# Will this change to a Trainium2 kernel pass its check?

The kernel runs 3 model parts in a row (dinov, qwen, clip) on the 8 cores of one Trainium2 chip. It is written with Tile and Bass and kept as a source tree under src/, which a build step joins into one file. The check builds it, runs it in the instruction-level simulator with the race detector on, and compares the outputs with a reference. The source before the change passes.

## The change

~~~diff
--- a/src/clip/ffn.py
+++ b/src/clip/ffn.py
@@ -9,6 +9,11 @@
     bias = k.col("b_up", l)
     groups = tile_groups(n)
     event = {groups[-1][0]: ("used_up", l, ch.name), groups[-2][0]: ("hid", l, ch.name)}
+    def gate(at, cols, z, t):
+        yield Cost(("dve", dve(cols, 0.1)), side=True, rank=5, sets=event.get(at))
+        out = hid[:, at : at + cols // n, :].rearrange("p f n -> p (f n)")
+        k.planner.mark = twice_gated(nc, out, t, z)
+    gates = ()
     for at, count in groups:
         for i in range(count):
             yield Cost(("pe", mm(n, MT)), bank=None if i else "mm", keep=not i, needs=[arrival, ("w_up", l)], rank=5)
@@ -19,17 +24,16 @@
                 ps = k.bank("mm", [P, count, n], F32)
             cols = slice((at + i) * P, (at + i + 1) * P)
             sums(nc, ps[:, i, :], [(w[m][:, cols], h[:, :, m, :]) for m in range(MT)])
+        yield from gates
         cols = count * n
-        yield Cost(
-            ("dve", dve(cols, 0.1)), ("act", act(cols, 0.25)), ("dve", dve(cols, 0.1)), side=True, free=True,
-            hold=0, rank=5, sets=event.get(at),
-        )
+        yield Cost(("dve", dve(cols, 0.1)), ("act", act(cols, 0.25)), side=True, free=True, hold=0, rank=5)
         z = k.tile("up_z", [P, 512], F32)[:, :cols]
         t = k.tile("tanh", [P, 512], F32)[:, :cols]
         z3 = z.rearrange("p (f n) -> p f n", f=count)
         nc.vector.tensor_tensor(z3, ps[:], spread(bias[:, at : at + count], 2, n), op=ALU.add)
         tanh(nc, t, z, 1.702)
-        k.planner.mark = twice_gated(nc, hid[:, at : at + count, :].rearrange("p f n -> p (f n)"), t, z)
+        gates = gate(at, cols, z, t)
+    yield from gates
 def ffn_down(k, ch, l):
     nc, n = k.nc, ch.n
     late = tile_groups(n)[-1][0]
--- a/src/common/planner.py
+++ b/src/common/planner.py
@@ -15,7 +15,7 @@
 def dve(n, fixed=0.09):
     return fixed + 0.00104 * n
 class ArrayClock:
-    WINDOW, LOW, HIGH, SLOW = 3.4, 1.3, 2.4, 1.0
+    WINDOW, LOW, HIGH, SLOW = 3.4, 1.3, 2.4, 1.65
     def __init__(self):
         self.busy, self.end, self.warm = self.WINDOW, 0.0, True
     def run(self, start, cost):
~~~

## Review

The diff moves the gate multiply of each group in src/clip/ffn.py into a later step, behind the next group's matmuls or, for the last group, after the loop, so tiles up_z and tanh live longer. What does the whole file hold around the hunk, and who reads hid, z and t afterwards?

~~~text
$ cat -n src/clip/ffn.py | sed -n '1,70p'
1	from src.clip.attention import grouped, partials
2	from src.clip.config import FT, MT, tile_groups
3	from src.common.matmul import copy_out, spread, sums
4	from src.common.names import ALU, BF16, F32, P
5	from src.common.planner import Cost, act, dve, mm
6	from src.common.softmax import tanh, twice_gated
7	def ffn_up(k, ch, l, arrival):
8	    nc, n = k.nc, ch.n
9	    bias = k.col("b_up", l)
10	    groups = tile_groups(n)
11	    event = {groups[-1][0]: ("used_up", l, ch.name), groups[-2][0]: ("hid", l, ch.name)}
12	    for at, count in groups:
13	        for i in range(count):
14	            yield Cost(("pe", mm(n, MT)), bank=None if i else "mm", keep=not i, needs=[arrival, ("w_up", l)], rank=5)
15	            if not i:
16	                if not at:
17	                    h, w = k.t[f"hm_{ch.name}"], k.weights["w_up", l]
18	                    hid = k.keep(f"hid_{ch.name}", [P, FT, n], BF16, f"hid_{ch.name}")
19	                ps = k.bank("mm", [P, count, n], F32)
20	            cols = slice((at + i) * P, (at + i + 1) * P)
21	            sums(nc, ps[:, i, :], [(w[m][:, cols], h[:, :, m, :]) for m in range(MT)])
22	        cols = count * n
23	        yield Cost(
24	            ("dve", dve(cols, 0.1)), ("act", act(cols, 0.25)), ("dve", dve(cols, 0.1)), side=True, free=True,
25	            hold=0, rank=5, sets=event.get(at),
26	        )
27	        z = k.tile("up_z", [P, 512], F32)[:, :cols]
28	        t = k.tile("tanh", [P, 512], F32)[:, :cols]
29	        z3 = z.rearrange("p (f n) -> p f n", f=count)
30	        nc.vector.tensor_tensor(z3, ps[:], spread(bias[:, at : at + count], 2, n), op=ALU.add)
31	        tanh(nc, t, z, 1.702)
32	        k.planner.mark = twice_gated(nc, hid[:, at : at + count, :].rearrange("p f n -> p (f n)"), t, z)
33	def ffn_down(k, ch, l):
34	    nc, n = k.nc, ch.n
35	    late = tile_groups(n)[-1][0]
36	    for g, (at, count) in enumerate(tile_groups(n)):
37	        passes = [(0, late), (late, FT)] if not g else [(0, FT)]
38	        for lo, hi in passes:
39	            for i in range(count):
40	                first = not i and not lo
41	                yield Cost(
42	                    ("pe", mm(n, hi - lo)), join=not i and lo > 0, bank="mm" if first else None, keep=first,
43	                    needs=[("w_down", l)] + ([("hid", l, ch.name)] if not at and first else []), rank=5,
44	                )
45	                if first:
46	                    if not at:
47	                        hid, part, w = k.t[f"hid_{ch.name}"], partials(k, ch), k.weights["w_down", l]
48	                    ps = k.bank("mm", [P, count, n], F32)
49	                cols = slice((at + i) * P, (at + i + 1) * P)
50	                sums(
51	                    nc, ps[:, i, :], [(w[f][:, cols], hid[:, f, :]) for f in range(lo, hi)],
52	                    first=lo == 0 and (len(passes) == 1 or not i), last=hi == FT, skip_group_check=len(passes) > 1,
53	                )
54	        last = {"sets": ("used_down", l, ch.name)} if at + count == MT else {}
55	        yield Cost(("act", act(count * n)), side=True, free=True, rank=5, **last)
56	        k.planner.mark = copy_out(nc.scalar, *grouped(ps, part, at, count), scale=0.5)
~~~

src/clip/ffn.py lines 11, 25 and 43 show that the events used_up and hid ride on the gate step and that ffn_down needs hid in line 43. Following those names and the tiles up_z and tanh from the hunk: where are the events, tiles and generators used or sized across src?

~~~text
$ grep -rnE 'used_up|"hid|hid_|ffn_up|ffn_down|up_z|"tanh"|SLOW|twice_gated|tile_groups' src
src/qwen/config.py:28:        for name in ("h1", "qT", "mix", "h2", "hid", "h1in", "h2in", "orecv", "yin", "split"):
src/qwen/ffn.py:6:from src.common.softmax import tanh, twice_gated
src/qwen/ffn.py:24:    hid = k.tile("hid", [P, FT, CT], BF16, f"hid{l}_{ch}")
src/qwen/ffn.py:43:            twice_gated(nc, th[:n], th[:n], ps)
src/qwen/ffn.py:133:    hid = k.hid[ch] = k.tile("hid", [P, FT, CT], BF16, f"hid{l}_{ch}")
src/qwen/ffn.py:148:            out.mark(twice_gated(nc, th[:n], th[:n], gate))
src/common/softmax.py:46:def twice_gated(nc, out, t, x):
src/common/planner.py:18:    WINDOW, LOW, HIGH, SLOW = 3.4, 1.3, 2.4, 1.0
src/common/planner.py:24:        took = cost if self.warm else cost * self.SLOW
src/clip/stages.py:7:from src.clip.ffn import ffn_down, ffn_up
src/clip/stages.py:53:        yield from ffn_up(k, ch, l, ("hm", l, name))
src/clip/stages.py:54:        yield from ffn_down(k, ch, l)
src/clip/stages.py:79:    yield Cost(("pool", 0.0), needs=[("used_up", 0, CHUNKS[0].name)], rank=9)
src/clip/stages.py:81:        needs = [(("used_up", "used_down")[i // 2], 0, CHUNKS[i % 2].name)]
src/clip/config.py:28:def tile_groups(n, count=MT):
src/clip/plan.py:20:    at = p.row(at, "last:rest", hid_a=2560)
src/clip/plan.py:32:    p.row("qwen.sm", "start:rest", up_z=(2048, 2), tanh=(2048, 2), vown_b=640)
src/clip/plan.py:36:        "qwen.wgate2", "start:rest", **landing, part_b=2560, hid_b=2560, hid_c=1280, ln_x=(640, 2), ln_c=(1280, 2),
src/clip/attention.py:1:from src.clip.config import CHUNKS, HD, MASKED, MT, QK_SCALE, tile_groups
src/clip/attention.py:132:    for at, count in tile_groups(n):
src/clip/ffn.py:2:from src.clip.config import FT, MT, tile_groups
src/clip/ffn.py:6:from src.common.softmax import tanh, twice_gated
src/clip/ffn.py:7:def ffn_up(k, ch, l, arrival):
src/clip/ffn.py:10:    groups = tile_groups(n)
src/clip/ffn.py:11:    event = {groups[-1][0]: ("used_up", l, ch.name), groups[-2][0]: ("hid", l, ch.name)}
src/clip/ffn.py:18:                    hid = k.keep(f"hid_{ch.name}", [P, FT, n], BF16, f"hid_{ch.name}")
src/clip/ffn.py:27:        z = k.tile("up_z", [P, 512], F32)[:, :cols]
src/clip/ffn.py:28:        t = k.tile("tanh", [P, 512], F32)[:, :cols]
src/clip/ffn.py:32:        k.planner.mark = twice_gated(nc, hid[:, at : at + count, :].rearrange("p f n -> p (f n)"), t, z)
src/clip/ffn.py:33:def ffn_down(k, ch, l):
src/clip/ffn.py:35:    late = tile_groups(n)[-1][0]
src/clip/ffn.py:36:    for g, (at, count) in enumerate(tile_groups(n)):
src/clip/ffn.py:43:                    needs=[("w_down", l)] + ([("hid", l, ch.name)] if not at and first else []), rank=5,
src/clip/ffn.py:47:                        hid, part, w = k.t[f"hid_{ch.name}"], partials(k, ch), k.weights["w_down", l]
src/clip/qkv.py:20:    hv = k.keep(f"hv_{ch.name}", [P, MT, ch.n], BF16, f"hid_{ch.name}")
src/dinov/down.py:11:    hid = k.hid if half == 0 else k.hid_got
src/dinov/plan.py:29:        "late", "oproj:second", hid=(2304, 4), hid_got=(2304, 4), x2h=6912, rows0=1024, rows1=1024, rows2=512, rows3=512,
src/dinov/gate_up.py:13:    k.hid, k.hid_got = ([k.tile(n, [P, 2, FPS, TL], BF16, f"{n}{i}") for i in parts] for n in ("hid", "hid_got"))
src/dinov/gate_up.py:15:    k.exchange.open(Block([k.h2all, *k.hid_got, k.x2h], G + len(parts) + 1))
src/dinov/gate_up.py:55:        k.exchange.swap((k.hid_got[f // FPS][:], k.hid[f // FPS][:]))
~~~

The grep shows up_z=(2048, 2) and tanh=(2048, 2) in src/clip/plan.py line 32 with vown_b in one row, and used_up read by src/clip/stages.py lines 79-81. Hazards now: slot overlap through the longer lives, events set early or late, and side order. Which bytes do the rows near line 32 give?

~~~text
$ cat -n src/clip/plan.py | sed -n '1,60p'
1	from src.common.arena import Plan
2	def plan(before):
3	    p = Plan("clip", before)
4	    named = lambda size, bases, ch: {f"{base}_{ch}": size for base in bases}
5	    own = ("q", "kown", "mix")
6	    norm = {name: (32, 2) for name in ("fn_mv", "fn_rstd")}
7	    p.row(
8	        "kept", "last:rest", pick128=64, pick64=32, first_raw=64, first_cols=96, vec_rows0=256, vec_rows1=256,
9	        vec_rows2=256, vec0=160, vec1=160, vec2=320, b_k4=32, x_a=1280, koth0_a=768, voth0_a=640, fn_stats=(96, 2),
10	        **norm, part_a=2560,
11	    )
12	    p.row("qwen.x0", "start:rest", x_b=1280, x_c=640, part_c=1280, **named(768, own[:2], "b"), kown_c=384)
13	    p.row("qwen.wgate1", "tail:rest", probs=(1280, 7), **named(768, own, "a"), vown_a=640)
14	    p.row("qwen.wk", "last:rest", w_k=6400, w_v=6400, mask_run=2560, w_q=7680)
15	    at = p.row("qwen.wgate0", "tail:rest", pt=(2048, 2))
16	    others = {"koth0_b": 768, "voth0_b": 640} | {f"{x}1_{ch}": n for ch in "ab" for x, n in (("koth", 768), ("voth", 640))}
17	    p.row(at, "start:rest", **others, koth0_c=384, koth1_c=384, v_tail0=640, v_tail1=640, mix_b=768)
18	    p.row("late", "start", xn_b=2560, xn_c=2560)
19	    at = p.row("late", "rest", w_down=(2560, 10))
20	    at = p.row(at, "last:rest", hid_a=2560)
21	    p.row(at, "tail:rest", smask=(2560, 4))
22	    p.row("qwen.h2all", "start:rest", yall=15360)
23	    p.row("qwen.orecv", "last:rest", recva_a=1920)
24	    at = p.row("qwen.wo0", "last:rest", w_o=(2560, 3))
25	    at = p.row(at, "last:start", rows_a=2560, rows_b=2560, rows_c=2560)
26	    at = p.row(at, "last:tail", xn_a=2560)
27	    p.row(at, "tail:rest", rowmax=(32, 8))
28	    p.row("rows_a", "rest", y_a=2560, y_b=2560, y_c=2560)
29	    p.row("xn_a", "rest", x_out=(640, 3))
30	    at = p.row("qwen.wd0", "tail:rest", w_up=(2560, 10))
31	    p.row(at, "start:rest", q_c=384, mix_c=384)
32	    p.row("qwen.sm", "start:rest", up_z=(2048, 2), tanh=(2048, 2), vown_b=640)
33	    landing = {f"{x}{w}_{ch}": n for ch, h, r in (("a", 2560, 1920), ("b", 2560, 1920), ("c", 1280, 960)) for w in "am"
34	               for x, n in (("h", h), ("recv", r)) if (x, w, ch) != ("recv", "a", "a")}
35	    p.row(
36	        "qwen.wgate2", "start:rest", **landing, part_b=2560, hid_b=2560, hid_c=1280, ln_x=(640, 2), ln_c=(1280, 2),
37	        ln_sq=(640, 2), ln_var=(128, 2), rs_y=(128, 2), rs_r=(128, 2), rs_p=(128, 2), ln_cg=(1280, 2),
38	    )
39	    p.banks(0, "last:rest", t=(1, 2))
40	    p.banks(2, "tail:rest", mm=(1, 3), s=(1, 2))
41	    return p
~~~

src/clip/stages.py lines 53-54 chain ffn_up to ffn_down and lines 79-81 need used_up and used_down, as the earlier grep printed. How often do the chunks' generators run ffn_up?

~~~text
$ cat -n src/clip/stages.py | sed -n '1,80p'
1	import itertools
2	from src.clip.attention import attend, project_out
3	from src.clip.config import CHUNKS, Clip, DIM, LAYERS, PSUM_BUFS
4	from src.clip.exchanges import (
5	    RINGS, RINGS_KV, all_gather, first_block, open_block, scatter_partials, send_cost, swap,
6	)
7	from src.clip.ffn import ffn_down, ffn_up
8	from src.clip.loads import first_loads, weight_stream
9	from src.clip.norm import add_bias, layer_norm, reduce_partials
10	from src.clip.output import finish
11	from src.clip.qkv import line_up, make_attention_tiles, project_k, project_q, project_v, zero_rows
12	from src.clip.start import beside_last, first_norm, first_residual, spread_first_gains, spread_vectors, token_rows
13	from src.common.driver import pieces
14	from src.common.names import BF16, P
15	from src.common.planner import Cost, Planner
16	from src.common.rows import Handover
17	BLOCK = 8
18	PRIORITY = {"w": (-1,) * 100, "v": (9,)}
19	def ready(k, ch):
20	    yield from line_up(k, ch, 0)
21	    yield from first_residual(k, ch)
22	    yield from add_bias(k, ch, 0, "b_o")
23	def chunk_stream(k, ch):
24	    name = ch.name
25	    first = ch is CHUNKS[0]
26	    if not first:
27	        yield from first_norm(k, ch)
28	    yield Cost(("pool", 0.3), rank=2)
29	    make_attention_tiles(k, ch)
30	    zero_rows(k, ch)
31	    for l in range(LAYERS):
32	        if l:
33	            yield from line_up(k, ch, l)
34	        yield from project_k(k, ch, l)
35	        yield send_cost(("k", l, name), ch, RINGS_KV)
36	        swap(k, ch, l, "k")
37	        if not (l or first):
38	            yield from ready(k, ch)
39	        yield from project_v(k, ch, l)
40	        yield send_cost(("v", l, name), ch, RINGS_KV)
41	        swap(k, ch, l, "v")
42	        yield from project_q(k, ch, l)
43	        yield from attend(k, ch, l)
44	        yield from project_out(k, ch, l)
45	        yield send_cost(("po", l, name), ch, RINGS)
46	        scatter_partials(k, ch, l, "a")
47	        yield from reduce_partials(k, ch, "a", ("po", l, name))
48	        yield Cost(("pool", 0.0), needs=[("landed",)])
49	        yield from layer_norm(k, ch, l, 1)
50	        yield send_cost(("hm", l, name), ch, RINGS)
51	        all_gather(k, ch, "m")
52	        yield from add_bias(k, ch, l, "b_down")
53	        yield from ffn_up(k, ch, l, ("hm", l, name))
54	        yield from ffn_down(k, ch, l)
55	        yield send_cost(("pd", l, name), ch, RINGS)
56	        scatter_partials(k, ch, l, "m")
57	        yield from reduce_partials(k, ch, "m", ("pd", l, name))
58	        if l + 1 < LAYERS:
59	            yield from layer_norm(k, ch, l + 1, 0)
60	            yield send_cost(("ha", l + 1, name), ch, RINGS)
61	            all_gather(k, ch, "a")
62	            yield from add_bias(k, ch, l + 1, "b_o")
63	            yield Cost(("pool", 0.0), needs=[("ha", l + 1, name)])
64	    yield from finish(k, ch)
65	def ahead(*parts):
66	    k = Clip(*parts)
67	    k.planner = Planner(PSUM_BUFS, PRIORITY, BLOCK)
68	    rows = [k.keep(f"rows_{ch.name}", [P, DIM], BF16) for ch in CHUNKS]
69	    return k, Handover(k.inbound, [rows[:2], rows[1:]], token_rows(k)), first_block(k)
70	def beside(k):
71	    beside_last(k)
72	    k.stream.plan(first_loads(k))
73	def early(k, outbound):
74	    outbound.arrive(0)
75	    spread_first_gains(k)
76	    ch = CHUNKS[0]
77	    yield from pieces(itertools.chain(spread_vectors(k, 1), first_norm(k, ch), ready(k, ch)), at_once=2)
78	def forward(k, image):
79	    yield Cost(("pool", 0.0), needs=[("used_up", 0, CHUNKS[0].name)], rank=9)
80	    for i, piece in enumerate(image.pieces(4, "image", k.exchange)):
~~~

src/clip/plan.py line 32 gives up_z and tanh two slots each, while line 53 of src/clip/stages.py runs ffn_up once per chunk and layer, and the names a, b and c appear in the plan; the chunks' interleaving was not in lines 1-80. From the hunk's planner.mark: who reads mark in the planner file?

~~~text
$ grep -rnE '\.mark\b|CHUNKS\b|def |PSUM_BUFS|BUFS' src/common/planner.py
4:    def __init__(
11:def mm(n, count=1):
13:def act(n, fixed=0.17):
15:def dve(n, fixed=0.09):
19:    def __init__(self):
21:    def run(self, start, cost):
31:    def __init__(self, name, gen, order, index):
35:    def take_cost(self):
43:    def __init__(self, banks, priority, block):
49:        self.mark = None
50:    def due(self):
53:    def spawn(self, name, gen, index=0):
55:    def choose(self):
80:    def advance(self, s):
104:        self.marks.append((t, self.mark))
~~~

The diff also edits src/common/planner.py at SLOW, and the step fields side, free, hold and sets and the planner's own mark are read there. How does the planner pick the next stream?

~~~text
$ cat -n src/common/planner.py | sed -n '1,80p'
1	import math
2	from src.common.driver import Driver, Stream
3	class Cost:
4	    def __init__(
5	        self, *ops, join=False, side=False, bank=None, banks=1, hold=None, keep=False, free=False,
6	        needs=(), sets=None, lag=0.0, rank=5,
7	    ):
8	        self.ops, self.join, self.side, self.hold = ops, join, side, hold
9	        self.bank, self.banks, self.keep, self.free = bank, banks, keep, free
10	        self.needs, self.sets, self.lag, self.rank = needs, sets, lag, rank
11	def mm(n, count=1):
12	    return count * (n / 2000 + 0.0025)
13	def act(n, fixed=0.17):
14	    return fixed + 0.00083 * n
15	def dve(n, fixed=0.09):
16	    return fixed + 0.00104 * n
17	class ArrayClock:
18	    WINDOW, LOW, HIGH, SLOW = 3.4, 1.3, 2.4, 1.0
19	    def __init__(self):
20	        self.busy, self.end, self.warm = self.WINDOW, 0.0, True
21	    def run(self, start, cost):
22	        self.busy *= math.exp(-(start - self.end) / self.WINDOW)
23	        self.warm = self.warm and self.busy >= self.LOW
24	        took = cost if self.warm else cost * self.SLOW
25	        left = math.exp(-took / self.WINDOW)
26	        self.busy = round(self.busy * left + self.WINDOW * (1 - left), 9)
27	        self.warm = self.warm or self.busy > self.HIGH
28	        self.end = start + took
29	        return took
30	class Steps(Stream):
31	    def __init__(self, name, gen, order, index):
32	        super().__init__(gen, order, 0.0)
33	        self.name, self.done, self.holding, self.index = name, 0.0, [], index
34	        self.take_cost()
35	    def take_cost(self):
36	        self.cost = next(self.gen, None)
37	        self.needs = () if self.cost is None else self.cost.needs
38	NEVER = 1e9
39	HOP = 0.08
40	EAGER = 0.3
41	SLACK = 0.1
42	class Planner(Driver):
43	    def __init__(self, banks, priority, block):
44	        super().__init__()
45	        self.clock = dict.fromkeys(("pe", "act", "dve", "pool", "dma", "ring"), 0.0)
46	        self.banks = {tag: [[0.0] for _ in range(n)] for tag, n in banks.items()}
47	        self.array, self.priority, self.block = ArrayClock(), priority, block
48	        self.marks = [(0.0, None)]
49	        self.mark = None
50	    def due(self):
51	        marks = [(end, ins) for end, ins in self.marks if ins is not None and end <= self.now]
52	        return max(marks, key=lambda m: m[0])[1] if marks else None
53	    def spawn(self, name, gen, index=0):
54	        self.streams.append(Steps(name, gen, len(self.streams), index))
55	    def choose(self):
56	        self.streams = [s for s in self.streams if s.cost is not None]
57	        options = []
58	        for s in self.streams:
59	            c, at = s.cost, self.since(s)
60	            if at is None:
61	                continue
62	            if c.join or c.side:
63	                at = max(at, s.done + HOP)
64	            if not c.side:
65	                at = max(at, self.clock[c.ops[0][0]])
66	            if c.bank:
67	                at = max(at, *(cell[0] for cell in self.banks[c.bank][: c.banks]))
68	            if at < NEVER:
69	                tuned = self.priority.get(s.name, ())
70	                i = s.index // self.block
71	                rank = tuned[i] if i < len(tuned) else c.rank
72	                eager = EAGER if rank <= 2 and c.ops[0][0] != "pe" else 0.0
73	                options.append((at - eager, rank, s.rank, s, at))
74	        assert options or not self.streams, [(s.name, s.needs) for s in self.streams]
75	        if options:
76	            first = min(o[0] for o in options)
77	            near = [o for o in options if o[0] <= first + SLACK]
78	            *_, s, self.now = min(near, key=lambda o: (o[1], o[0], o[2]))
79	            return s
80	    def advance(self, s):
~~~

src/common/planner.py lines 55-79 show that a side step starts no sooner than s.done plus HOP of its own stream, and that rank and time choose among the streams. Continuing in that file: how does advance set banks, events and marks?

~~~text
$ cat -n src/common/planner.py | sed -n '80,135p'
80	    def advance(self, s):
81	        c, t, held = s.cost, self.now, NEVER
82	        if c.sets and c.sets[0] in ("k", "po", "hm", "pd", "out") : print("PLAN", c.sets, round(self.now, 1))
83	        for i, (engine, cost) in enumerate(c.ops):
84	            t = max(t + (HOP if i else 0), self.clock[engine])
85	            t += self.array.run(t, cost) if engine == "pe" else cost
86	            self.clock[engine] = t
87	            if i == (len(c.ops) - 1 if c.hold is None else c.hold):
88	                held = t
89	        if c.bank:
90	            taken = [[NEVER if c.keep else held] for _ in range(c.banks)]
91	            self.banks[c.bank] = self.banks[c.bank][c.banks :] + taken
92	            s.holding += taken if c.keep else []
93	        if c.free:
94	            for cell in s.holding:
95	                cell[0] = held
96	            s.holding = []
97	        if not c.side:
98	            s.at = self.now
99	        s.done = max(s.done, t)
100	        if c.sets:
101	            self.events[c.sets] = t + c.lag
102	        s.take_cost()
103	        s.index += 1
104	        self.marks.append((t, self.mark))
~~~

src/clip/plan.py line 32 places up_z, tanh and vown_b through Plan.row, imported from src/common/arena.py in line 1. How does the arena place each tile and the two slots?

~~~text
$ cat -n src/common/arena.py | sed -n '1,80p'
1	import math
2	from concourse import mybir
3	from src.common.names import F32, P
4	STAGES = (
5	    "ln1", "attend", "oproj", "gates", "gates2", "down",
6	    "second",
7	    "chains", "passes", "last",
8	    "tail",
9	    "start", "rest",
10	)
11	BANK_BYTES = 2048
12	SIZES = {
13	    "shared": 1600,
14	    "kept": 12544,
15	    "small": 1376,
16	    "early": 12288,
17	    "queue": 36864,
18	    "late": 38656,
19	    "wide": 72640,
20	    "right": 36864,
21	}
22	AREAS, END = {}, 0
23	for _name, _size in SIZES.items():
24	    AREAS[_name] = END
25	    END += _size
26	class Slot:
27	    def __init__(self, start, size, bufs, life):
28	        first, _, last = life.partition(":")
29	        self.start, self.size, self.bufs, self.end = start, size, bufs, start + size * bufs
30	        self.first, self.last = STAGES.index(first), STAGES.index(last or first)
31	    def meets(self, other):
32	        bytes_meet = self.start < other.end and other.start < self.end
33	        return bytes_meet and self.first <= other.last and other.first <= self.last
34	class Plan:
35	    def __init__(self, layer, before=()):
36	        self.layer, self.sbuf, self.psum = layer, {}, {}
37	        self.places = dict(AREAS)
38	        for plan in before:
39	            self.places |= {f"{plan.layer}.{name}": slot.start for name, slot in plan.sbuf.items()}
40	            self.places |= {f"{plan.layer}.{name}.end": slot.end for name, slot in plan.sbuf.items()}
41	    def row(self, at, life, **slots):
42	        return self._row(self.sbuf, self.places.get(at, at), life, slots)
43	    def banks(self, at, life, **slots):
44	        return self._row(self.psum, at, life, slots)
45	    def _row(self, space, at, life, slots):
46	        for name, size in slots.items():
47	            assert name not in space, f"{self.layer}: slot {name} is planned twice"
48	            size, bufs = size if isinstance(size, tuple) else (size, 1)
49	            slot = Slot(at, size, bufs, life)
50	            if name != "_":
51	                space[name] = slot
52	                self.places[name] = slot.start
53	            at = slot.end
54	        return at
55	def check(plans, space, end):
56	    slots = [(f"{p.layer}.{name}", s) for p in plans for name, s in getattr(p, space).items()]
57	    for i, (name, s) in enumerate(slots):
58	        assert s.end <= end, f"{space}: {name} ends at {s.end}, behind {end}"
59	        for other, o in slots[:i]:
60	            assert not s.meets(o), f"{space}: {name} ({s.start}-{s.end}) and {other} ({o.start}-{o.end}) meet"
61	class Tiles:
62	    def __init__(self, arena, plan):
63	        self.arena, self.plan = arena, plan
64	    def _tile(self, pool, space, unit, slot, shape, dtype, name):
65	        s = space[slot]
66	        size = math.prod(shape[1:]) * mybir.dt.size(dtype)
67	        assert shape[0] <= P and size <= s.size * unit, f"{self.plan.layer}.{slot}: {shape} needs {size} bytes"
68	        tag = f"{self.plan.layer}_{slot}"
69	        return pool.tile(shape, dtype, name=name or tag, tag=tag, bufs=s.bufs, offset=s.start * unit)
70	    def tile(self, slot, shape, dtype, name=None):
71	        return self._tile(self.arena.sbuf, self.plan.sbuf, 1, slot, shape, dtype, name)
72	    def bank(self, slot, shape, dtype, name=None):
73	        return self._tile(self.arena.psum, self.plan.psum, BANK_BYTES, slot, shape, dtype, name)
74	    def whole(self, slot, dtype=F32, name=None):
75	        return self.bank(slot, [P, BANK_BYTES // mybir.dt.size(dtype)], dtype, name)
76	class Arena:
77	    def __init__(self, tc, stack, plans):
78	        check(plans, "sbuf", END)
79	        check(plans, "psum", 8)
80	        self.sbuf = stack.enter_context(tc.sbuf_pool(name="sbuf", bufs=1, reuse_waits="tile"))
~~~

From reuse_waits="tile" in line 80 of src/common/arena.py: where do the libraries decide what a new tile in an occupied slot waits for?

~~~text
$ grep -rnE 'reuse_waits|released|stale|still in use|evict' lib/concourse/tile.py
(library or docs, not printed)
~~~

The grep in tile.py pointed only to lines 751 and 2724, neither about reuse_waits. Where under lib/concourse is reuse_waits read?

~~~text
$ grep -rnE 'reuse_waits|def (_?release|rotate|_alloc_slot|allocate_tile)|older tile|still (live|held|referenced)|after (its|it was) releas|released (tile|slot)|has been released' lib/concourse
(library or docs, not printed)
~~~

From ("w_up", l) in src/clip/ffn.py line 14 and weight_stream in src/clip/stages.py line 8: what lets w_up arrive, and how does mark reach the loads?

~~~text
$ cat -n src/clip/loads.py | sed -n '1,60p'
1	from src.clip.config import CHUNKS, DIM, HD, LAYERS, MT, QKV
2	from src.common.names import P
3	from src.common.planner import Cost
4	from src.common.stream import by_partition, by_tile, in_parts, onto, weight
5	Q4, K4_COPY = 256, 320
6	def projection(k, name, l, src, window):
7	    shape = [P, MT, QKV + (HD if name == "w_q" else 0)]
8	    return weight(k, (name, l), name, shape, lambda t: in_parts(t[:, :, 0:QKV], src, 5), window)
9	def first_loads(k):
10	    names = ("w_k", "w_v", "w_q")
11	    return {("g", 1, 1, 1): [projection(k, n, 0, by_partition(k.ins[n][0]), 2) for n in names] + output(k, 0, 2)}
12	def output(k, l, window):
13	    k.weights["w_o", l] = k.w_o
14	    rows = lambda m: slice(0, HD if m == 2 else P)
15	    src = lambda m: k.ins["w_o"][l, m * P : m * P + rows(m).stop, :]
16	    return [onto(w, [(w[rows(m), :], src(m))], window) for m, w in enumerate(k.w_o)]
17	RATE = {1: 0.10, 2: 0.17}
18	DEPTH = {"qkv": (None, 1), "o": (2, 1), "up": (2, 1), "down": (2, 2)}
19	def used(name, l):
20	    return [(f"used_{name}", l, ch.name) for ch in CHUNKS] if l >= 0 else []
21	def weight_stream(k, chores):
22	    issue = lambda load: k.stream.issue(load, k.planner.due())
23	    for l in range(LAYERS):
24	        depth = DEPTH["qkv"][l]
25	        for i, name in enumerate(("w_k", "w_v", "w_q") if l else ()):
26	            needs = [] if i else used("qkv", l - 1)
27	            yield Cost(("dma", 0.82 / RATE[depth]), needs=needs, sets=(name, l), lag=2.0)
28	            issue(projection(k, name, l, by_tile(k.ins[name][l]), depth))
29	        if l:
30	            depth = DEPTH["o"][l]
31	            yield Cost(("dma", 0.82 / RATE[depth]), needs=used("o", l - 1), sets=("w_o", l), lag=2.0)
32	            for load in output(k, l, depth):
33	                issue(load)
34	        for name in ("up", "down"):
35	            depth, src = DEPTH[name][l], by_tile(k.ins[f"w_{name}"][l])
36	            for m in range(MT):
37	                last = {"sets": (f"w_{name}", l), "lag": 2.0} if m == MT - 1 else {}
38	                needs = [] if m else used(name, l - 1) or [("landed",)]
39	                if name == "down" and not l and not m:
40	                    needs = [("normed", ch.name) for ch in CHUNKS[1:]]
41	                yield Cost(("dma", 0.33 / RATE[depth]), needs=needs, **last)
42	                issue(weight(k, (f"w_{name}", l), f"w_{name}", [P, DIM], lambda t: [(t[:], src[:, m, :])], depth))
43	        for chore in chores if l else ():
44	            yield Cost(("dma", 0.5 / RATE[2]), needs=[("image",)])
45	            chore(k.planner.due())
~~~

src/clip/loads.py lines 36-42 release w_up for a layer by one event after its last of MT loads, so waiting chunks may enter ffn_up together; issue passes planner.due() to the stream. From src/clip/stages.py lines 23 and 78: in which order are the chunk streams spawned, and can a later chunk lead an earlier one?

~~~text
$ cat -n src/clip/stages.py | sed -n '78,130p'
78	def forward(k, image):
79	    yield Cost(("pool", 0.0), needs=[("used_up", 0, CHUNKS[0].name)], rank=9)
80	    for i, piece in enumerate(image.pieces(4, "image", k.exchange)):
81	        needs = [(("used_up", "used_down")[i // 2], 0, CHUNKS[i % 2].name)]
82	        yield Cost(("pool", 0.25), ("ring", 0.5), needs=needs, rank=9)
83	        piece()
84	    yield Cost(("pool", 0.0), join=True, rank=9, sets=("image",), lag=10.0)
85	    image.land()
86	def run(k, image, finals):
87	    planner = k.planner
88	    with k.tc.manual_schedule():
89	        k.inbound.leave()
90	        open_block(k, image.landing("image"))
91	        planner.events.update(dict.fromkeys([(f"w_{i}", 0) for i in "kvqo"] + [("cols", 1)], 0.0))
92	        planner.spawn("q", finals(planner))
93	        planner.spawn("w", weight_stream(k, image.stores(4)))
94	        for ch in CHUNKS:
95	            planner.spawn(ch.name, chunk_stream(k, ch))
96	        planner.spawn("v", spread_vectors(k, 2, 0))
97	        planner.spawn("i", forward(k, image))
98	        planner.run()
99	        k.inbound.close()
100	        k.exchange.close()
~~~

src/clip/stages.py lines 94-95 spawn chunk streams in CHUNKS order but give no rule that an earlier chunk always leads; line 88 uses manual_schedule. The slot hazard between chunks therefore stays open on the lines read. Does the check on the changed kernel find a cycle on up_z or tanh?

## Verdict

1. The change emits each twice_gated in a step of its own, behind the next group's matmuls or, for the last group, after the loop, and before its stream takes its next up_z and tanh tiles; SLOW 1.65 lengthens planned cold matmuls.
2. Before, src/clip/ffn.py lines 27-32 took z and t and used them to the end in one step, so no other stream came between. Now other chunks can.
3. Events: hid and used_up ride on the gates. The last gate precedes ffn_down (src/clip/stages.py lines 53-54), so every group of hid is written before it is read. used_up falls after the last matmuls, and src/clip/loads.py line 38 waits for it. Closed.
4. PSUM: the bias add is the reader of ps and stays in the free step with hold=0 (planner lines 87-96). Closed.
5. mark may be an older instruction at a free step; loads.py line 22 hands due() to the stream. Its use there was not read; likely pacing. Open, light.
6. Heaviest: up_z and tanh have two slots (src/clip/plan.py line 32) for the chunk streams, and the planner does not count them. One chunk holding a gate while others take two tiles would likely deadlock. Equal ranks fall to time, then to s.rank (planner line 78), likely spawn order; a leading chunk likely finishes its gate before two further takes. The release rule and Driver ranks were not read, so this stays open, weighed as likely harmless.
7. Result: likely passes.

Forecast: passes.

## The check

~~~text
tile_stack_dinov_qwen_clip.py: 49 modules, 3570 lines
Relative error of output 0 in the simulator: 2.994e-03
Relative error of output 1 in the simulator: 5.937e-03
Relative error of output 2 in the simulator: 6.088e-03
1 passed
~~~

## What the pass rests on

The changed kernel passed, so the slot hazard on up_z and tanh that was left open did not come out, though the pass does not show why. From the PLAN print in src/common/planner.py line 82: at which planned times does hm fall for the chunks, and do they suggest overlapping ffn_up streams?

~~~text
$ grep -rnE 'PLAN \('"'"'(hm|pd|po|k)'"'"'' check.log
(not printed)
~~~

The log gives hm of layer 0 at 73.7 for chunk b and 74.2 for chunk c, so both may stand in ffn_up together; it does not show their tile order. Line 32 of src/clip/plan.py gives up_z two slots. Does taking one away, with all byte offsets kept, make a chunk wait on another's deferred gate?

The second slot of up_z lets one chunk hold z for its deferred gate while another chunk takes its own z. With the deferral, twice_gated of one stream can be emitted after other streams' steps. With one slot and manual_schedule, the z of chunk c, taken while chunk b still owes a gate, would wait for a release behind that gate, which stands later in the emitted order on likely the same engine. Tile's scheduler should then report a deadlock over tile slots at the build. The padding keeps the places of tanh and vown_b unchanged.

~~~diff
--- a/src/clip/plan.py
+++ b/src/clip/plan.py
@@ -29,7 +29,7 @@
     p.row("xn_a", "rest", x_out=(640, 3))
     at = p.row("qwen.wd0", "tail:rest", w_up=(2560, 10))
     p.row(at, "start:rest", q_c=384, mix_c=384)
-    p.row("qwen.sm", "start:rest", up_z=(2048, 2), tanh=(2048, 2), vown_b=640)
+    p.row("qwen.sm", "start:rest", up_z=2048, _=2048, tanh=(2048, 2), vown_b=640)
     landing = {f"{x}{w}_{ch}": n for ch, h, r in (("a", 2560, 1920), ("b", 2560, 1920), ("c", 1280, 960)) for w in "am"
                for x, n in (("h", h), ("recv", r)) if (x, w, ch) != ("recv", "a", "a")}
     p.row(
~~~

The build should stop with a deadlock: Tile's scheduler should name a tile waiting for the slot of clip_up_z, whose release likely stands behind a deferred gate of another chunk.

~~~text
tile_stack_dinov_qwen_clip.py: 49 modules, 3570 lines
E   concourse.bass_interp.DeadlockException: Deadlock detected!
E   Tile clip_up_z_29473 (needed by I-29475, InstTensorTensor from src/clip/ffn.py:33) is waiting for a slot of tag 'clip_up_z' (without tag= or offset=, a tile's tag is its name) of pool 'sbuf' (bufs=1); all of that tag's slots are held by clip_up_z_29426.
E   Tile clip_mm_29795 (needed by I-29796, InstMatmult from src/common/matmul.py:10) is waiting for a slot of tag 'clip_mm' (without tag= or offset=, a tile's tag is its name) of pool 'psum' (bufs=3); all of that tag's slots are held by clip_mm_29303, clip_mm_29430, clip_mm_29737.
E   If the tiles on a line above must be live at the same time, raise bufs= for their tag or give some of them another tag.
E   If tiles on the same bytes must be live at the same time, give one of them other bytes, for example with offset= or a larger ring window.
Core 0 deadlocked waiting for tile slot clip_up_z_29473 (space=SB, bytes=262144, tag=Some("clip_up_z_sbuf_95")) in I-29475
Core 0 deadlocked waiting for tile slot clip_mm_29795 (space=PSUM, bytes=262144, tag=Some("clip_mm_psum_98")) in I-29796
(cores stuck: [0]; every core's waits and its program are in check.log)
1 failed
~~~

## Why

In the changed src/clip/ffn.py, one step fills `up_z` and `tanh`, and a later step reads them in `twice_gated`. A stream emits its pending gate before it takes its next `up_z`, but the planner may run other chunk streams in between, and src/clip/plan.py line 32 gives `up_z` two slots. With one slot and the other places kept, the build deadlocked: `clip_up_z_29473` waited for the slot held by `clip_up_z_29426`. So this order needs the second `up_z` slot. The message names no chunks; the runs do not isolate `tanh`'s second slot, SLOW or the moved events, and one slot with the gate undeferred was not run. In these runs two `up_z` slots held with the gate in the same step and with it deferred; one slot with it deferred deadlocked.

Read before the verdict: src/clip/ffn.py:1-70, src/clip/plan.py:1-60, src/clip/stages.py:1-80, src/common/planner.py:1-80, src/common/planner.py:80-135, src/common/arena.py:1-80, src/clip/loads.py:1-60, src/clip/stages.py:78-130.
